# Will this change to a Trainium2 kernel pass its check?

The kernel runs 3 model parts in a row (whispe, codegen350, persimmon) on the 8 cores of one Trainium2 chip. It is written with Tile and Bass and kept as a source tree under src/, which a build step joins into one file. The check builds it, runs it in the instruction-level simulator with the race detector on, and compares the outputs with a reference. The source before the change passes.

## The change

~~~diff
--- a/src/common/consts.py
+++ b/src/common/consts.py
@@ -3,7 +3,7 @@
 MASKED = -1e30
 class Consts:
     def __init__(self, env, pool):
-        nc = env.nc
+        nc, self.pool = env.nc, pool
         self.ident = pool.tile([P, P], BF16, name="ident")
         make_identity(nc, self.ident[:])
         self.mask = pool.tile([P, P], BF16, name="causal")
--- a/src/common/fold.py
+++ b/src/common/fold.py
@@ -12,11 +12,14 @@
         else:
             env.nc.vector.tensor_scalar(w[:, kt, :], w[:, kt, :], gain[:, kt : kt + 1], None, op0=ALU.mult)
         yield
-def fold_twice(env, w, gain):
-    nc, half = env.nc, w.shape[1] // 2
+def scale_high(env, w, gain):
+    half = w.shape[1] // 2
+    for kt in range(half, 2 * half):
+        env.nc.gpsimd.tensor_scalar(w[:, kt, :], w[:, kt, :], gain[:, kt : kt + 1], 1.0, op0=ALU.mult, op1=ALU.mult)
+        yield
+def add_high(env, w, gain):
+    half = w.shape[1] // 2
     for kt in range(half):
-        low, high = w[:, kt, :], w[:, kt + half, :]
-        nc.scalar.mul(high, high, gain[:, kt + half : kt + half + 1])
-        nc.vector.scalar_tensor_tensor(low, low, gain[:, kt : kt + 1], high, op0=ALU.mult, op1=ALU.add)
+        env.nc.vector.scalar_tensor_tensor(w[:, kt, :], w[:, kt, :], gain[:, kt : kt + 1], w[:, kt + half, :], op0=ALU.mult, op1=ALU.add)
         yield
 
--- a/src/common/norms.py
+++ b/src/common/norms.py
@@ -1,5 +1,4 @@
 from src.common.env import ACT, ALU, BF16, F32, P
-from src.common.rsqrt import rsqrt
 CHUNK = 512
 def row_moments(env, pool, mv, x):
     nc = env.nc
@@ -29,10 +28,19 @@
     for t in range(tiles):
         nc.tensor.matmul(sums[:, 1, :], env.consts.ones[:], sq[:, t, :], start=t == 0, stop=t == tiles - 1)
     yield
-    h = rsqrt(env, pool, sums[:, 1, :], 1.0 / dim, eps)
+    std, scale = (pool.tile([P, n], F32, name=f"lc_{k}", bufs=1) for k in ("std", "scale"))
+    nc.scalar.activation(std[:], sums[:, 1, :], ACT.Sqrt, bias=eps_tile(env, pool, eps), scale=1.0 / dim)
+    nc.vector.reciprocal(scale[:], std[:])
     for first, out in outs.items():
         part = slice(first, first + out.shape[2])
-        scale = h[:, part].unsqueeze(1).broadcast_to(list(out.shape))
-        nc.vector.scalar_tensor_tensor(out, c[:, :, part], -2.0, scale, op0=ALU.mult, op1=ALU.mult)
+        nc.vector.tensor_tensor(out, c[:, :, part], scale[:, part].unsqueeze(1).broadcast_to(list(out.shape)), op=ALU.mult)
         sent(first)
+def eps_tile(env, pool, eps):
+    if not hasattr(env.consts, "eps"):
+        env.consts.eps = {}
+    if eps not in env.consts.eps:
+        tile = env.consts.pool.tile([P, 1], F32, name="eps")
+        env.nc.gpsimd.memset(tile[:], eps)
+        env.consts.eps[eps] = tile
+    return env.consts.eps[eps][:]
 
--- a/src/common/rsqrt.py
+++ b/src/common/rsqrt.py
@@ -1,23 +1,4 @@
-from src.common.env import ALU, F32, U32
-MAGIC = 0x5F3759DF
-STEPS = 3
-def rsqrt(env, pool, total, scale, eps):
-    nc = env.nc
-    shape = list(total.shape)
-    v, g, h, t = (pool.tile(shape, F32, name=f"rs_{n}", bufs=1) for n in "vght")
-    bits = pool.tile(shape, U32, name="rs_bits", bufs=1)
-    nc.vector.tensor_scalar(v[:], total, scale, eps, op0=ALU.mult, op1=ALU.add)
-    nc.vector.tensor_single_scalar(bits[:], v[:].bitcast(U32), 1, op=ALU.logical_shift_right)
-    nc.vector.tensor_scalar(bits[:], bits[:], -1.0, float(MAGIC), op0=ALU.mult, op1=ALU.add)
-    y = bits[:].bitcast(F32)
-    nc.vector.tensor_tensor(g[:], v[:], y, op=ALU.mult)
-    nc.vector.tensor_scalar(h[:], y, 0.5, None, op0=ALU.mult)
-    for step in range(STEPS):
-        nc.vector.tensor_tensor(t[:], g[:], h[:], op=ALU.mult)
-        if step < STEPS - 1:
-            nc.vector.scalar_tensor_tensor(g[:], t[:], 1.5, g[:], op0=ALU.subtract, op1=ALU.mult)
-        nc.vector.scalar_tensor_tensor(h[:], t[:], 1.5, h[:], op0=ALU.subtract, op1=ALU.mult)
-    return h
+from src.common.env import ALU
 def rsqrt_pool(env, out, var, eps, power):
     nc = env.nc
     nc.gpsimd.tensor_scalar(out, var, eps, 1.0, op0=ALU.add, op1=ALU.mult)
--- a/src/common/softmax.py
+++ b/src/common/softmax.py
@@ -1,8 +1,8 @@
 from src.common.env import ACT, ALU, AXIS, BF16, F32, P
 CHUNK = 512
 class Unit:
-    def __init__(self, q, k, v, head, head_dim, qt, keys, causal, out):
-        self.q, self.k, self.v, self.qt, self.keys, self.causal, self.out = q, k, v, qt, keys, causal, out
+    def __init__(self, q, k, v, head, head_dim, qt, keys, causal, out, urgent=False):
+        self.q, self.k, self.v, self.qt, self.keys, self.causal, self.out, self.urgent = q, k, v, qt, keys, causal, out, urgent
         self.e = slice(head * head_dim, (head + 1) * head_dim)
         self.tiles = keys // P
 class Pipeline:
@@ -40,19 +40,29 @@
         for rt in range(u.tiles):
             self.env.nc.tensor.matmul(u.out()[u.e, :], u.v[:, rt, u.e], u.pt[:, rt, :], start=rt == 0, stop=rt == u.tiles - 1)
     def run(self, units, after, warm=None):
-        n = len(units)
+        n, late = len(units), []
         for i in range(-2, n + 1):
             if i + 2 < n:
                 self.score(units[i + 2])
-            self.env.consts.warm(self.env, (warm or {}).get(i, 0), self.turns.next())
+            if i < 1:
+                self._warm(warm, i)
             if 0 <= i + 1 < n:
                 self.exp(units[i + 1])
             if 0 <= i < n:
                 self.divide(units[i])
+            for u in late:
+                after(u)
+            late = []
             if 0 <= i < n:
                 self.turn(units[i])
             if 0 <= i - 1:
                 self.mix(units[i - 1])
-                after(units[i - 1])
+                late = [units[i - 1]]
+            if late and (late[0].urgent or i == n):
+                after(late.pop())
+            if i > 0:
+                self._warm(warm, i)
             yield i
+    def _warm(self, warm, i):
+        self.env.consts.warm(self.env, (warm or {}).get(i, 0), self.turns.next())
 
--- a/src/persimmon/setup.py
+++ b/src/persimmon/setup.py
@@ -1,5 +1,5 @@
 from src.common.env import ALU, BF16, F32, P
-from src.common.fold import fold_bias, fold_twice
+from src.common.fold import add_high, fold_bias, scale_high
 from src.common.vectors import load_rows, turn_rows
 from src.persimmon import config as C
 class State:
@@ -23,8 +23,10 @@
     yield from fold_bias(env, ps, st.w_up, st.cols.exact("b_m"))
     st.b_up = const.tile([P, C.HT], F32, name="p_b_up")
     env.nc.vector.tensor_tensor(st.b_up[:], ps[:], st.cols.col("b_up"), op=ALU.add)
-    yield
-    yield from fold_twice(env, st.w_up, st.cols.col("g_m"))
+def scale(env, st):
+    return scale_high(env, st.w_up, st.cols.col("g_m"))
+def add(env, st):
+    return add_high(env, st.w_up, st.cols.col("g_m"))
 def place(env, st):
     a = env.arena
     st.hid = a.place("p.hid", [P, C.HT, C.TOKENS], BF16)
--- a/src/schedule.py
+++ b/src/schedule.py
@@ -29,7 +29,7 @@
         env.consts.warm(env, 26)
         att = whispe_front(env, const, pool, w)
         w_setup.place_hidden(env, w)
-        whispe_attention(env, const, pool, w, c, p, att)
+        whispe_attention(env, const, pool, w, c, att)
         whispe_mlp(env, const, pool, w, c, p)
         codegen(env, const, pool, w, c, p)
         persimmon(env, w, c, p)
@@ -70,41 +70,38 @@
     project.values(2)
     project.turned("q", 2)
     return att
-def whispe_attention(env, const, pool, w, c, p, att):
-    warm = env.consts.warm
+def whispe_attention(env, const, pool, w, c, att):
     fold = w_setup.fold(env, w, const)
-    p_fold = p_setup.fold(env, p, const)
     play((att, 2), fold)
     for _ in range(8):
         play(att, fold)
     c_setup.widen(env, c)
-    p_setup.turn(env, p, const)
     merge = w_merge.merge(env, w, pool, 0)
     play(merge, (att, 2))
-    for _ in range(8):
-        play(p_fold)
-        warm(env, 1, 5)
-    drain(merge)
-    play(p_fold, att, (p_fold, 3), att)
-    c_setup.turn(env, c, const)
-    drain(p_fold, att, fold)
+    drain(merge, att, fold)
+    env.consts.warm(env, 4, 5)
 def whispe_mlp(env, const, pool, w, c, p):
     fold = c_setup.fold(env, c, const)
-    play((fold, 14))
     merge = w_merge.merge(env, w, pool, 1)
     up = w_mlp.up(env, w, 1)
-    play(merge, up, (fold, 3), merge, up, merge, (fold, 3), up, merge, up)
-    weave(w_mlp.up(env, w, 0), fold)
-    drain(fold, w_mlp.down(env, w, 1, part(env, 0)), w_mlp.down(env, w, 0, part(env, 1)))
+    play(merge, up, merge, up, merge, up, merge, up)
+    c_setup.turn(env, c, const)
+    weave(w_mlp.up(env, w, 0), chain(fold))
+    play((fold, 4))
+    for b in (1, 0):
+        for _ in w_mlp.down(env, w, b, part(env, 1 - b)):
+            play((fold, 2))
+    p_setup.turn(env, p, const)
+    drain(fold)
     c_setup.place(env, c)
     finish = w_mlp.Finish(env, w, 0, 6)
-    up = w_mlp.up(env, w, 2)
+    up, p_fold = w_mlp.up(env, w, 2), p_setup.fold(env, p, const)
     play(up, up)
     finish.take(1, True)
-    play(up, up)
+    play(up, up, (p_fold, 4))
     finish.take(0, False)
     finish.write()
-    drain(c_norm.norm_in(env, c, pool, w.y0, 7), w_mlp.down(env, w, 2, part(env, 0)))
+    drain(c_norm.norm_in(env, c, pool, w.y0, 7), w_mlp.down(env, w, 2, part(env, 0)), p_fold, p_setup.scale(env, p))
 def codegen(env, const, pool, w, c, p):
     project = c_qkv.Project(env, c, pool)
     drain(project.run(1), c_mlp.up(env, c, 1))
@@ -115,9 +112,12 @@
     down = [c_mlp.Down(env, c, b, part(env, b)) for b in (0, 1)]
     weave(c_attention.attention(env, c, pool, 1), down[1].mlp())
     drain(down[1].attention())
-    drain(project.queries(0))
+    add = p_setup.add(env, p)
+    queries = project.queries(0)
+    play(queries, (add, 2))
+    drain(queries)
     att = c_attention.attention(env, c, pool, 0)
-    play((att, 3))
+    play((att, 2), add, att)
     c_mlp.finish(env, c, w.y0, 1, 7)
     p_setup.place(env, p)
     y1 = c.y1[:, :, 32:64]
@@ -128,7 +128,7 @@
     play(norm, att)
     drain(norm)
     p_finish.send_residual(env, p, y1)
-    drain(att, up, down[0].mlp())
+    drain(att, add, up, down[0].mlp())
     last = w_mlp.Finish(env, w, 1, 3)
     last.take(2, True)
     last.write()
--- a/src/whispe/attention.py
+++ b/src/whispe/attention.py
@@ -9,7 +9,7 @@
     units, banks, left = [], {}, [4, 2]
     for qt in order:
         for h in range(C.HEADS_HERE):
-            units.append(Unit(st.q, st.k, st.v, h, C.HEAD_DIM, qt, C.TOKENS, False, lambda qt=qt: mixed(qt)))
+            units.append(Unit(st.q, st.k, st.v, h, C.HEAD_DIM, qt, C.TOKENS, False, lambda qt=qt: mixed(qt), h and qt in (order[3], order[-1])))
     def mixed(qt):
         if qt not in banks:
             banks[qt] = a.bank(6, [P, P], F32, "w_m")
@@ -23,5 +23,5 @@
         left[g] -= 1
         if not left[g]:
             env.exchange.scatter(box.mix[g][:], st.mix[g][:].rearrange("p s i -> p (s i)"))
-    return pipe.run(units, after, {-1: 3, 0: 5, **{i: 2 for i in range(1, 12)}})
+    return pipe.run(units, after, {-1: 3, 0: 5, 1: 2, 2: 2, **{i: 1 for i in range(3, 12)}})
 
~~~

## Review

The diff moves Persimmon's fold, replaces the rsqrt helper by an activation with a bias tile taken from the constants pool, and delays the softmax callback. In what order do the stages run before the change, and which pools do they get?

~~~text
$ cat -n src/schedule.py | sed -n '1,80p'
1	from src.codegen350 import attention as c_attention
2	from src.codegen350 import mlp as c_mlp
3	from src.codegen350 import norm_in as c_norm
4	from src.codegen350 import qkv as c_qkv
5	from src.codegen350 import setup as c_setup
6	from src.common.env import BF16, P, RANKS
7	from src.common.exchange import Exchange
8	from src.common.order import chain, drain, play, weave
9	from src.common.stream import Stream
10	from src.common.vectors import BiasRows
11	from src.persimmon import finish as p_finish
12	from src.persimmon import mlp as p_mlp
13	from src.persimmon import norm_in as p_norm
14	from src.persimmon import setup as p_setup
15	from src.whispe import attention as w_attention
16	from src.whispe import merge as w_merge
17	from src.whispe import mlp as w_mlp
18	from src.whispe import norm_in as w_norm
19	from src.whispe import qkv as w_qkv
20	from src.whispe import setup as w_setup
21	def run(env, stack, const, pool):
22	    env.stream, env.bias = Stream(env), BiasRows(env, const, 1024)
23	    w, c, p = w_setup.load(env, const), c_setup.load_small(env, const), p_setup.load_small(env, const)
24	    c_setup.load(env, c)
25	    p_setup.load(env, p, "w_up")
26	    env.exchange = Exchange(env, stack, 24)
27	    w_setup.place(env, w)
28	    with env.tc.manual_schedule():
29	        env.consts.warm(env, 26)
30	        att = whispe_front(env, const, pool, w)
31	        w_setup.place_hidden(env, w)
32	        whispe_attention(env, const, pool, w, c, p, att)
33	        whispe_mlp(env, const, pool, w, c, p)
34	        codegen(env, const, pool, w, c, p)
35	        persimmon(env, w, c, p)
36	def part(env, n):
37	    return env.arena.place(f"part{n % 2}", [P, RANKS, 256], BF16)
38	def whispe_front(env, const, pool, w):
39	    norm, project, warm = w_norm.NormIn(env, w, pool), w_qkv.Project(env, w), env.consts.warm
40	    w_setup.turn_gains(env, w, const)
41	    norm.moments(0)
42	    norm.normalize(0)
43	    norm.moments(1)
44	    norm.normalize(1)
45	    for tt in (2, 3, 4):
46	        norm.moments(tt)
47	    norm.turn(0, 2)
48	    warm(env, 2)
49	    norm.affine(0)
50	    w_setup.turn(env, w, const)
51	    norm.normalize(2)
52	    norm.normalize(3)
53	    norm.moments(5)
54	    project.turned("k", 0)
55	    project.turned("q", 0)
56	    project.values(0)
57	    norm.turn(1, 2)
58	    norm.affine(1)
59	    norm.normalize(4)
60	    norm.normalize(5)
61	    project.turned("k", 1)
62	    project.turned("q", 1)
63	    project.values(1)
64	    norm.turn(2, 2)
65	    warm(env, 3)
66	    norm.affine(2)
67	    project.turned("k", 2)
68	    att = w_attention.attention(env, w, pool, (2, 3, 0, 1, 4, 5))
69	    play(att)
70	    project.values(2)
71	    project.turned("q", 2)
72	    return att
73	def whispe_attention(env, const, pool, w, c, p, att):
74	    warm = env.consts.warm
75	    fold = w_setup.fold(env, w, const)
76	    p_fold = p_setup.fold(env, p, const)
77	    play((att, 2), fold)
78	    for _ in range(8):
79	        play(att, fold)
80	    c_setup.widen(env, c)
~~~

Before the change, whispe_attention makes p_fold. How do Persimmon's load, turn, fold and place treat the weights and their memory?

~~~text
$ cat -n src/persimmon/setup.py | sed -n '1,34p'
1	from src.common.env import ALU, BF16, F32, P
2	from src.common.fold import fold_bias, fold_twice
3	from src.common.vectors import load_rows, turn_rows
4	from src.persimmon import config as C
5	class State:
6	    pass
7	def load_small(env, const):
8	    st = State()
9	    w = lambda n: env.ins["persimmon_" + n]
10	    sec = env.stream.section("persimmon_small")
11	    st.rows, st.spans = load_rows(const, sec, {k: w(k) for k in ("g_m", "b_m", "b_up")}, "p", None)
12	    env.bias.add_load(sec, "p.b_down", w("b_down"), None)
13	    sec.issue()
14	    return st
15	def load(env, st, name, behind=None):
16	    sec = env.stream.section(f"persimmon_{name}")
17	    setattr(st, name, sec.weight(f"p.{name}", env.ins["persimmon_" + name], 8))
18	    sec.issue(behind=behind)
19	def turn(env, st, const):
20	    st.cols = turn_rows(env, const, env.arena.bank(3, [P, 128], BF16, "cols"), st.rows, st.spans, "p")
21	def fold(env, st, const):
22	    ps = env.arena.bank(3, [P, C.HT], F32, "fold")
23	    yield from fold_bias(env, ps, st.w_up, st.cols.exact("b_m"))
24	    st.b_up = const.tile([P, C.HT], F32, name="p_b_up")
25	    env.nc.vector.tensor_tensor(st.b_up[:], ps[:], st.cols.col("b_up"), op=ALU.add)
26	    yield
27	    yield from fold_twice(env, st.w_up, st.cols.col("g_m"))
28	def place(env, st):
29	    a = env.arena
30	    st.hid = a.place("p.hid", [P, C.HT, C.TOKENS], BF16)
31	    st.xn_own = a.place("p.xn_own", [P, C.KH, C.BLOCK], BF16)
32	    st.twice = a.place("p.twice", [P, 2, C.KH, C.BLOCK], BF16)
33	    st.x_flat = a.place("p.x_flat", [P, 2, C.TOKENS], BF16)
34	    st.y2 = a.place("p.y2", [P, C.TT, C.COLS], BF16)
~~~

Persimmon's fold takes bank 3 at its first step (persimmon/setup.py 22). How does src/common/arena.py place tiles and banks, and what does it check?

~~~text
$ cat -n src/common/arena.py | sed -n '1,54p'
1	from concourse import mybir
2	BANK, FLOAT32 = 2048, mybir.dt.float32
3	BLOCKS = range(3)
4	def _row(base, *items):
5	    out = {}
6	    for name, size in items:
7	        out[name] = (base, size)
8	        base += size
9	    return out
10	def _end(row):
11	    return max(a + n for a, n in row.values())
12	_W1 = _row(0, ("w.w_k", 2048), ("w.w_q", 2048), ("w.w_v", 2048), ("w.w_o", 16384), ("w.w_up", 8192), ("w.w_down", 8192))
13	_W2 = _row(_end(_W1), ("c.w_kqv", 6144), ("c.w_o", 2048), ("c.w_up", 8192), ("c.w_down", 8192))
14	_W3 = _row(_end(_W2), ("p.w_up", 32768), ("p.w_down", 32768))
15	_HID = _row(0, *[(f"w.hid{b}", 2048) for b in BLOCKS])
16	_P_ACT = _row(_W1["w.w_o"][0], ("p.hid", 4096), ("p.xn_own", 512), ("p.twice", 1024))
17	_IN = _row(_end(_W3), ("in.mix0", 1024), ("in.mix1", 512), *[(f"in.h{b}", 4096) for b in BLOCKS], *[(f"in.parts{b}", 4096) for b in BLOCKS], ("in.cols", 1024))
18	_FRONT = _row(_end(_IN), *[(f"w.x{t}", 2048) for t in range(6)], ("w.q", 1536), ("w.k", 1536), ("w.v", 1536), ("w.h", 12288))
19	_SOFT = _row(_end(_IN), *[(f"w.p{i}", 1536) for i in BLOCKS], *[(f"w.pt{i}", 1536) for i in BLOCKS])
20	_C_ACT = _row(_end(_IN), ("c.h_own", 1024), ("c.q", 1024), ("c.k", 1024), ("c.v", 1024), ("c.mix", 1024), ("c.hid", 4096),
21	              *[(f"c.p{i}", 1024) for i in range(2)], *[(f"c.pt{i}", 1024) for i in range(2)], ("c.y1", 1024))
22	_TABLES = _row(_FRONT["w.h"][0], ("c.wide", 2048))
23	_PART = _row(_FRONT["w.h"][0], ("part0", 4096), ("part1", 4096), ("w.rows", 2048), ("c.rows", 2048))
24	_BACK = _row(_end(_FRONT), ("w.mix0", 1024), ("w.mix1", 512), ("w.x1", 3072), *[(f"w.h2_own{b}", 512) for b in BLOCKS], ("w.y0", 1536), ("w.own", 2048))
25	_P_BACK = _row(_end(_FRONT), ("p.x_flat", 1024), ("p.y2", 1024), ("p.pos0", 1024), ("p.pos1", 1024))
26	PLAN = {**_W1, **_W2, **_W3, **_HID, **_P_ACT, **_IN, **_FRONT, **_SOFT, **_C_ACT, **_TABLES, **_PART, **_BACK, **_P_BACK}
27	class Arena:
28	    def __init__(self, env, stack):
29	        self.sbuf = stack.enter_context(env.tc.tile_pool(name="arena", bufs=1))
30	        self.psum = stack.enter_context(env.tc.psum_pool(name="banks", bufs=1))
31	    def place(self, name, shape, dtype):
32	        at, size = PLAN[name]
33	        n = {"bfloat16": 2, "float32": 4}[dtype.name]
34	        for d in shape[1:]:
35	            n *= d
36	        assert n <= size, (name, n, size)
37	        return self.sbuf.tile(list(shape), dtype, name=name.replace(".", "_"), offset=at)
38	    def bank(self, first, shape, dtype, name):
39	        return self.psum.tile(list(shape), dtype, name=name, tag=f"bank{first}_{name}", offset=first * BANK)
40	class Banks:
41	    def __init__(self, arena, firsts, name):
42	        self.arena, self.firsts, self.name, self.n = arena, firsts, name, 0
43	    def next(self):
44	        return self.firsts[self.n % len(self.firsts)]
45	    def take(self, shape, dtype):
46	        first = self.next()
47	        self.n += 1
48	        return self.arena.bank(first, shape, dtype, self.name)
49	class Ring:
50	    def __init__(self, arena, names):
51	        self.arena, self.names, self.n = arena, names, 0
52	    def take(self, shape, dtype):
53	        self.n += 1
54	        return self.arena.place(self.names[(self.n - 1) % len(self.names)], shape, dtype)
~~~

The arena has c.wide start at w.h. How does src/codegen350/setup.py load, widen, turn, fold and place CodeGen's weights?

~~~text
$ cat -n src/codegen350/setup.py | sed -n '1,66p'
1	from src.common.consts import make_pair_swap
2	from src.common.env import ALU, BF16, F32, P
3	from src.common.fold import fold_bias, fold_gain
4	from src.common.vectors import load_rows, turn_rows
5	from src.codegen350 import config as C
6	class State:
7	    pass
8	def load_small(env, const):
9	    st = State()
10	    w = lambda n: env.ins["codegen350_" + n]
11	    sec = env.stream.section("codegen_small")
12	    st.rows, st.spans = load_rows(const, sec, {k: w(k) for k in ("g_a", "b_a", "b_up")}, "c", None)
13	    env.bias.add_load(sec, "c.b_down", w("b_down"), None)
14	    st.tables = {}
15	    for n in ("cos", "sin"):
16	        st.tables[n] = const.tile([P, C.TT, C.ROTATED // 2], BF16, name=f"{n}_rows")
17	        sec.add(st.tables[n], st.tables[n][:], w(n).rearrange("(t p) j -> p t j", p=P), None)
18	    sec.issue()
19	    return st
20	def load(env, st):
21	    w = lambda n: env.ins["codegen350_" + n]
22	    sec = env.stream.section("codegen")
23	    st.w_kqv = env.arena.place("c.w_kqv", [P, C.KT, 3 * P], BF16)
24	    src = lambda n: w(n).rearrange("(t p) n -> p t n", p=P)
25	    sec.group(st.w_kqv, [(st.w_kqv[:, :, n * P : (n + 1) * P], src(f"w_{x}")) for n, x in enumerate("kqv")])
26	    for n, pieces in (("w_up", 4), ("w_o", 1), ("w_down", 4)):
27	        setattr(st, n, sec.weight(f"c.{n}", w(n), pieces))
28	    sec.issue()
29	def widen(env, st):
30	    nc = env.nc
31	    st.wide = env.arena.place("c.wide", [P, 2, C.TT, P], BF16)
32	    for n, rest in enumerate((1.0, 0.0)):
33	        wide, rows = st.wide[:, n, :, :], st.tables[("cos", "sin")[n]]
34	        nc.gpsimd.memset(wide, rest)
35	        for h in range(C.HEADS_HERE):
36	            pair = wide[:, :, h * C.HEAD_DIM : h * C.HEAD_DIM + C.ROTATED].rearrange("p t (j two) -> p t j two", two=2)
37	            for two in range(2):
38	                nc.gpsimd.tensor_copy(pair[:, :, :, two], rows[:])
39	def turn(env, st, const):
40	    nc = env.nc
41	    st.cols = turn_rows(env, const, env.arena.bank(3, [P, 128], BF16, "cols"), st.rows, st.spans, "c")
42	    st.cos, st.sin = (const.tile([P, C.TOKENS], BF16, name=f"c_{n}") for n in ("cos", "sin"))
43	    for n, table in enumerate((st.cos, st.sin)):
44	        turned = env.arena.bank(3, [P, C.TT, P], BF16, "table")
45	        for t in range(C.TT):
46	            nc.tensor.transpose(turned[:, t, :], st.wide[:, n, t, :], env.consts.ident[:])
47	        nc.scalar.copy(table[:], turned[:].rearrange("p t q -> p (t q)"))
48	    st.swap = make_pair_swap(env, const, env.consts.ident, C.HEADS_HERE, C.HEAD_DIM, C.ROTATED)
49	def fold(env, st, const):
50	    ps = env.arena.bank(3, [P, 3 + C.HT], F32, "fold")
51	    yield from fold_bias(env, ps[:, :3], st.w_kqv, st.cols.exact("b_a"))
52	    yield from fold_bias(env, ps[:, 3:], st.w_up, st.cols.exact("b_a"))
53	    st.bias = const.tile([P, 3 + C.HT], F32, name="c_bias")
54	    env.nc.vector.tensor_copy(st.bias[:, :3], ps[:, :3])
55	    env.nc.vector.tensor_scalar(st.bias[:, 1:2], ps[:, 1:2], C.SCALE, None, op0=ALU.mult)
56	    env.nc.vector.tensor_tensor(st.bias[:, 3:], ps[:, 3:], st.cols.col("b_up"), op=ALU.add)
57	    yield
58	    yield from fold_gain(env, st.w_kqv, st.cols.col("g_a"))
59	    yield from fold_gain(env, st.w_up, st.cols.col("g_a"))
60	def place(env, st):
61	    a = env.arena
62	    st.h_own = a.place("c.h_own", [P, C.BLOCKS, C.KT, C.BLOCK], BF16)
63	    st.q, st.k, st.mix = (a.place(f"c.{n}", [P, C.TOKENS], BF16) for n in ("q", "k", "mix"))
64	    st.v = a.place("c.v", [P, C.TT, P], BF16)
65	    st.hid = a.place("c.hid", [P, C.HT, C.TOKENS], BF16)
66	    st.y1 = a.place("c.y1", [P, C.KT, C.OWN], BF16)
~~~

The arena gives p.w_up its own range in _W3, while c.wide and part0 both start at w.h; banks are placed by first times 2048. CodeGen's fold also holds bank 3. How do the fold helpers read and write the weights, and in which steps?

~~~text
$ cat -n src/common/fold.py | sed -n '1,21p'
1	from src.common.env import ALU, P
2	def fold_bias(env, ps, w, bias):
3	    k_tiles = w.shape[1]
4	    for t in range(w.shape[2] // P):
5	        for kt in range(k_tiles):
6	            env.nc.tensor.matmul(ps[:, t : t + 1], w[:, kt, t * P : (t + 1) * P], bias[:, kt : kt + 1], start=kt == 0, stop=kt == k_tiles - 1)
7	        yield
8	def fold_gain(env, w, gain, engine="dve"):
9	    for kt in range(w.shape[1]):
10	        if engine == "pool":
11	            env.nc.gpsimd.tensor_scalar(w[:, kt, :], w[:, kt, :], gain[:, kt : kt + 1], 1.0, op0=ALU.mult, op1=ALU.mult)
12	        else:
13	            env.nc.vector.tensor_scalar(w[:, kt, :], w[:, kt, :], gain[:, kt : kt + 1], None, op0=ALU.mult)
14	        yield
15	def fold_twice(env, w, gain):
16	    nc, half = env.nc, w.shape[1] // 2
17	    for kt in range(half):
18	        low, high = w[:, kt, :], w[:, kt + half, :]
19	        nc.scalar.mul(high, high, gain[:, kt + half : kt + half + 1])
20	        nc.vector.scalar_tensor_tensor(low, low, gain[:, kt : kt + 1], high, op0=ALU.mult, op1=ALU.add)
21	        yield
~~~

What order do play, drain, weave and chain impose, and how many steps does each take from a generator?

~~~text
$ cat -n src/common/order.py | sed -n '1,28p'
1	def play(*line):
2	    for item in line:
3	        stage, n = item if isinstance(item, tuple) else (item, 1)
4	        for _ in range(n):
5	            if hasattr(stage, "__next__"):
6	                next(stage, None)
7	            else:
8	                stage()
9	def drain(*stages):
10	    for stage in stages:
11	        for _ in stage:
12	            pass
13	def chain(*stages):
14	    for stage in stages:
15	        if hasattr(stage, "__next__"):
16	            yield from stage
17	        else:
18	            made = stage()
19	            if hasattr(made, "__next__"):
20	                yield from made
21	            else:
22	                yield
23	def weave(main, *others, every=1, first=0):
24	    rest = chain(*others)
25	    for n, _ in enumerate(main):
26	        if n >= first and (n - first) % every == every - 1:
27	            next(rest, None)
28	    drain(rest)
~~~

(p_fold, 4) runs after the fourth step of up for block 2, then drain takes norm_in, w_mlp.down for block 2, and only then the rest of p_fold. Which banks do Whispe's up and down take?

~~~text
$ cat -n src/whispe/mlp.py | sed -n '1,35p'
1	from src.common.arena import Banks
2	from src.common.env import ACT, ALU, BF16, F32, P, RANKS
3	from src.common.mlp import Partial, hidden, total
4	from src.whispe import config as C
5	def up(env, st, b, banks=(0, 1)):
6	    def gelu(t, ps):
7	        env.nc.scalar.activation(st.hid[b][:, t, :], ps, ACT.Gelu_apprx_tanh, bias=st.b_up[:, t : t + 1])
8	    return hidden(env, Banks(env.arena, banks, "w_up"), st.w_up, lambda kt: env.exchange.inbox.h[b][:, :, kt, :], C.HT, gelu)
9	def down(env, st, b, part, banks=(2, 3, 4, 5)):
10	    terms = [(st.w_down[:, ht, :], st.hid[b][:, ht, :]) for ht in range(C.HT)]
11	    yield from Partial(env, Banks(env.arena, banks, "w_dn"), part, C.KT, ("dve", "act")).add(terms, True, True)
12	    env.exchange.scatter(env.exchange.inbox.parts[b][:], part[:].rearrange("p s f -> p (s f)"))
13	class Finish:
14	    def __init__(self, env, st, g, bank):
15	        self.env, self.st = env, st
16	        self.first, self.last = C.GROUPS[g]
17	        self.ps = env.arena.bank(bank, [P, C.KT, self.last - self.first], F32, "w_sum")
18	    def take(self, b, start):
19	        at = b * C.BLOCK - self.first
20	        parts = self.env.exchange.inbox.parts[b][:].rearrange("p r (k i) -> p r k i", i=C.BLOCK)
21	        total(self.env, self.ps[:, :, at : at + C.BLOCK], parts, self.env.consts.ident, start=start)
22	    def write(self):
23	        own = slice(self.first, self.last)
24	        for ct in range(C.KT):
25	            self.env.bias.onto_features("w.b_down", self.ps[:, ct, :], ct, True)
26	        self.env.nc.vector.tensor_tensor(self.st.y0[:, :, own], self.ps[:], self.st.x1[:, :, own], op=ALU.add)
27	def rows_out(env, st, bank):
28	    nc, y0 = env.nc, env.exchange.inbox.y0
29	    ps = env.arena.bank(bank, [C.OWN, C.DIM], BF16, "w_rows")
30	    for kt in range(C.KT):
31	        nc.tensor.transpose(ps[:, kt * P : (kt + 1) * P], st.y0[:, kt, :], env.consts.ident[:])
32	    rows = env.arena.place("w.rows", [C.OWN, C.DIM], BF16)
33	    nc.scalar.copy(rows[:], ps[:])
34	    by_core = y0[:, :].rearrange("(b r i) n -> r b i n", r=RANKS, i=C.BLOCK)
35	    env.exchange.to_zero(y0[:, :], lambda r: by_core[r], rows[:], lambda: nc.sync.dma_start(env.outs[0][:, :], y0[:, :]))
~~~

The hazard in view: p_fold holds bank 3 after four steps while w_mlp.down for block 2 cycles banks 2 to 5. Does Partial take bank 3?

~~~text
$ cat -n src/common/mlp.py | sed -n '1,40p'
1	from src.common.env import F32, P
2	SPAN, BLOCK = 256, 32
3	def hidden(env, banks, w, src, tiles, evacuate):
4	    nc = env.nc
5	    k_tiles = w.shape[1]
6	    for t in range(tiles):
7	        ps = banks.take([P, SPAN], F32)
8	        for kt in range(k_tiles):
9	            nc.tensor.matmul(ps[:], w[:, kt, t * P : (t + 1) * P], src(kt), start=kt == 0, stop=kt == k_tiles - 1)
10	        evacuate(t, ps[:])
11	        yield
12	class Partial:
13	    def __init__(self, env, banks, part, tiles, engines):
14	        self.env, self.part, self.tiles, self.engines = env, part, tiles, engines
15	        self.banks, self.open = banks, {}
16	    def add(self, terms, first, last):
17	        nc = self.env.nc
18	        for pair in range(self.tiles // 2):
19	            ps = self.open.get(pair) or self.banks.take([P, 2, SPAN], F32)
20	            self.open[pair] = ps
21	            for j in range(2):
22	                out = slice((2 * pair + j) * P, (2 * pair + j + 1) * P)
23	                for n, (w, src) in enumerate(terms):
24	                    start = first and n == 0 and j == 0
25	                    nc.tensor.matmul(ps[:, j, :], w[:, out], src, start=start, stop=last and n == len(terms) - 1, skip_group_check=True)
26	            if last:
27	                self._evacuate(pair, ps)
28	            yield
29	    def _evacuate(self, pair, ps):
30	        nc = self.env.nc
31	        dst = self.part[:, :, 2 * pair * BLOCK : (2 * pair + 2) * BLOCK].rearrange("p s (j i) -> p j s i", j=2)
32	        src = ps[:].rearrange("p j (s i) -> p j s i", i=BLOCK)
33	        if self.engines[pair % len(self.engines)] == "act":
34	            nc.scalar.copy(dst, src)
35	        else:
36	            nc.vector.tensor_copy(dst, src)
37	def total(env, ps, parts, ident, more=(), start=True):
38	    terms = [parts[:, r, :] for r in range(8)] + list(more)
39	    for n, term in enumerate(terms):
40	        env.nc.tensor.matmul(ps, ident[:], term, start=start and n == 0, stop=False, skip_group_check=True)
~~~

Partial.add makes C.KT // 2 tiles. Which C.HT does Persimmon's config set, so that the number of fold steps can be counted?

~~~text
$ grep -rnE . src/persimmon/config.py
1:ALL = ("core_a", "core_b", "hbm")
2:TOKENS, DIM, HIDDEN, EPS = 256, 2048, 8192, 1e-5
3:HALF = 1024
4:BLOCK = 32
5:KH = HALF // 128
6:KT = DIM // 128
7:HT = HIDDEN // 8 // 128
8:COLS = DIM // 8
9:TT = TOKENS // 128
10:SHARDS = {
11:    "persimmon_w_up": (None, ALL), "persimmon_b_up": (ALL,), "persimmon_w_down": (ALL, None), "persimmon_b_down": (ALL,),
12:}
~~~

Persimmon's HT is 8192 // 8 // 128 = 8. Which values do KT, HT and SPAN have in Whispe's configuration, so that the number of down tiles can be counted?

~~~text
$ cat -n src/whispe/config.py | sed -n '1,17p'
1	ALL = ("core_a", "core_b", "hbm")
2	TOKENS, DIM, HEADS, HEAD_DIM, HIDDEN = 768, 1024, 16, 64, 4096
3	EPS, SCALE = 1e-5, 0.125
4	HEADS_HERE = 2
5	BLOCK, BLOCKS = 32, 3
6	SPAN = 256
7	OWN = BLOCK * BLOCKS
8	GROUPS = ((0, 64), (64, 96))
9	KT = DIM // 128
10	HT = HIDDEN // 8 // 128
11	TT = TOKENS // 128
12	HALF = TOKENS // 2
13	SHARDS = {
14	    "whispe_w_q": (None, ALL), "whispe_w_k": (None, ALL), "whispe_w_v": (None, ALL),
15	    "whispe_b_q": (ALL,), "whispe_b_k": (ALL,), "whispe_b_v": (ALL,),
16	    "whispe_w_up": (None, ALL), "whispe_b_up": (ALL,), "whispe_w_down": (ALL, None),
17	}
~~~

Whispe's KT is 8, so four tiles take banks 2, 3, 4 and 5; pair 1 lands on bank 3. What do the pages in docs say on tiles placed at an explicit offset that overlap a tile still in use, on release, and on cycles?

~~~text
$ grep -rnE 'overlap|releas|deadlock|cycle of|explicit offset|offset=' docs
(library or docs, not printed)
~~~

The page 02-tile.md, lines 48 to 50, covers offset tiles. What happens when overlapping tiles are used alternately?

~~~text
$ cat -n docs/trainium-docs/programming-models/02-tile.md | sed -n '44,85p'
(library or docs, not printed)
~~~

The Tile page says that the first write of an offset tile waits for the last use of earlier written tiles on its bytes. Bank 3 decides: p_fold takes 4 steps, then w_mlp.down for block 2 runs whole. Does the check on the changed kernel stop in this cycle?

## Verdict

1. The change moves p_setup.fold into whispe_mlp. (p_fold, 4) runs after the fourth and last step of up for block 2, then drain takes norm_in, w_mlp.down for block 2, and only then the rest of p_fold.
2. Persimmon's fold takes bank 3 at its first step (persimmon/setup.py 22). HT is 8192 // 8 // 128 = 8, so four bias columns and the vector add that reads the whole tile are still to come.
3. whispe/mlp.py 9 gives down the banks 2, 3, 4, 5. With KT 8, Partial.add makes four tiles, and pair 1 takes bank 3. Its bytes include those of fold.
4. Before, p_fold was drained in whispe_attention, ahead of every down. Now the first matmul of pair 1 must wait for the last use of fold, which stands behind it in the manual order: the remaining matmuls on the same tensor engine, then the add. That is a cycle.
5. Closed: CodeGen's fold also holds bank 3, but weave drains it before down. c.wide is read by c_setup.turn before part0 is placed.
6. Open, lighter: CodeGen's attention callback, precision of Sqrt, Persimmon's scale and add.
7. The cycle weighs most; the build likely reports a deadlock.

Forecast: deadlock.

## The check

~~~text
tile_stack_whispe_codegen350_persimmon.py: 32 modules, 1171 lines
E   concourse.bass_interp.DeadlockException: Deadlock detected!
E   Tile w_dn_1694 (needed by I-1695, InstMatmult from src/common/mlp.py:25) is waiting for a slot of tag 'bank3_w_dn' of pool 'banks' (bufs=1); live tiles on the bytes of that tag's free slots: fold_1570.
E   If tiles on the same bytes must be live at the same time, give one of them other bytes, for example with offset= or a larger ring window.
Core 0 deadlocked waiting for tile slot w_dn_1694 (space=PSUM, bytes=262144, tag=Some("bank3_w_dn_banks_105")) in I-1695
(cores stuck: [0]; every core's waits and its program are in check.log)
1 failed
~~~

## Finding the cause

The check stopped at the build: w_dn_1694 of tag bank3_w_dn waits on the live tile fold_1570, the predicted cycle. The message and src/schedule.py name both sides. Does running the rest of p_fold ahead of w_mlp.down for block 2 let the check finish?

The message names w_dn_1694, tag bank3_w_dn, first needed by a matmul at src/common/mlp.py:25, and fold_1570 as the live tile on its bytes. Persimmon's fold places its tile in bank 3 (src/persimmon/setup.py, the bank(3, ..., "fold") line). The change plays four of its eight bias steps in whispe_mlp and leaves the other four and the vector add behind w_mlp.down for block 2 in the last drain. Down takes four tiles on banks 2, 3, 4, 5, so its second tile needs bank 3 while fold still has uses later in the manual order. The tile waits for uses that cannot come before it. The line of the change that set it off is the drain with p_fold placed after w_mlp.down.

~~~diff
--- a/src/schedule.py
+++ b/src/schedule.py
@@ -101,7 +101,7 @@
     play(up, up, (p_fold, 4))
     finish.take(0, False)
     finish.write()
-    drain(c_norm.norm_in(env, c, pool, w.y0, 7), w_mlp.down(env, w, 2, part(env, 0)), p_fold, p_setup.scale(env, p))
+    drain(c_norm.norm_in(env, c, pool, w.y0, 7), p_fold, w_mlp.down(env, w, 2, part(env, 0)), p_setup.scale(env, p))
 def codegen(env, const, pool, w, c, p):
     project = c_qkv.Project(env, c, pool)
     drain(project.run(1), c_mlp.up(env, c, 1))
~~~

The build likely orders every instruction, since fold has its last use before down takes bank 3, and the scale on Pool still follows the bias matmuls. The 8-core run and the comparison likely pass; the unread CodeGen attention callback is the main remaining doubt.

~~~text
tile_stack_whispe_codegen350_persimmon.py: 32 modules, 1171 lines
Relative error of output 0 in the simulator: 3.471e-03
Relative error of output 1 in the simulator: 5.095e-03
Relative error of output 2 in the simulator: 5.961e-03
1 passed
~~~

## Why

The build stopped with "Deadlock detected!", so the 8 cores never ran. In src/schedule.py the change played four steps of Persimmon's fold and left the rest in the last drain of whispe_mlp, behind w_mlp.down for block 2. The fold tile lies in bank 3 (src/persimmon/setup.py) and still had four bias columns and the vector add to come. Down takes banks 2 to 5 in turn, so its second tile, w_dn_1694, waited on the live fold_1570, whose remaining uses stood later in the manual order. The patch only moved p_fold ahead of that down within the drain, and the check passed, which bears this out.

In these runs, the kernel failed when Whispe's down took bank 3 between steps of Persimmon's fold on that bank, and passed when the fold was finished before that down began.

Read before the verdict: src/schedule.py:1-80, src/persimmon/setup.py:1-34, src/common/arena.py:1-54, src/codegen350/setup.py:1-66, src/common/fold.py:1-21, src/common/order.py:1-28, src/whispe/mlp.py:1-35, src/common/mlp.py:1-40, src/whispe/config.py:1-17, docs/trainium-docs/programming-models/02-tile.md:44-85.
